# Will this change to a Trainium2 kernel pass its check?

The kernel runs 3 model parts in a row (whispe, codegen350, persimmon) on the 8 cores of one Trainium2 chip. It is written with Tile and Bass and kept as a source tree under src/, which a build step joins into one file. The check builds it, runs it in the instruction-level simulator with the race detector on, and compares the outputs with a reference. The source before the change passes.

## The change

~~~diff
--- a/src/codegen350/plan.py
+++ b/src/codegen350/plan.py
@@ -5,16 +5,17 @@
 from src.common.heads import PITCH
 STAGES = ["codegen350.enter", "codegen350.qkv", "codegen350.attend", "codegen350.up", "codegen350.down", "codegen350.finish"]
 ENTER, QKV, ATTEND, UP, DOWN, FINISH = STAGES
+EARLY = "whispe.out"
 BUFS = [
     Buf("codegen350.ln.raw", (ROWS, 2, 6), F32, ENTER, ENTER),
     Buf("codegen350.ln.mv", (ROWS, 6), F32, ENTER, ENTER),
     Buf("codegen350.n", (ROWS, WIDTH), BF16, ENTER, ENTER),
     Buf("codegen350.own", (P, KT, ROWS), BF16, ENTER, QKV),
     Buf("codegen350.h", (P, CORES, KT, ROWS), BF16, ENTER, DOWN),
-    Buf("codegen350.angles", (P, 2, TILES, ROT // 2), BF16, ENTER, ENTER),
-    Buf("codegen350.turned", (ROT // 2, 2, TOKENS), BF16, ENTER, ENTER),
-    Buf("codegen350.cos", (P, TOKENS), BF16, ENTER, DOWN),
-    Buf("codegen350.sin", (P, TOKENS), BF16, ENTER, DOWN),
+    Buf("codegen350.angles", (P, 2, TILES, ROT // 2), BF16, EARLY, EARLY),
+    Buf("codegen350.turned", (ROT // 2, 2, TOKENS), BF16, EARLY, EARLY),
+    Buf("codegen350.cos", (P, TOKENS), BF16, EARLY, DOWN),
+    Buf("codegen350.sin", (P, TOKENS), BF16, EARLY, DOWN),
     Buf("codegen350.byc", (P, TOKENS), BF16, QKV, DOWN, 2),
     Buf("codegen350.bys", (P, TOKENS), BF16, QKV, DOWN, 2),
     Buf("codegen350.flat", (P, TOKENS), BF16, QKV, QKV),
--- a/src/common/consts.py
+++ b/src/common/consts.py
@@ -52,11 +52,13 @@
         rest = (np.arange(P) % HEAD >= ROT).astype(np.float32)[:, None]
         table = nc.inline_tensor(np.concatenate([PARTS[n]() for n in REST] + [rest], axis=1), name="const_table")
         raw, self.tile, self.rest = kit.sb("consts.raw"), kit.sb("consts"), kit.sb("rest")
-        kit.stream.fetch(raw, [(raw[:], table[:, :])], nc.scalar)
-        nc.gpsimd.tensor_copy(self.tile[:], raw[:, :WIDE])
-        nc.gpsimd.tensor_copy(self.rest[:], raw[:, WIDE:])
+        kit.stream.fetch(raw, [(raw[:], table[:, :])], nc.sync)
+        self.raw = raw
         at = 0
         for name, n in REST.items():
             setattr(self, name, self.tile[:, at : at + n])
             at += n
+    def cast_rest(self, kit):
+        kit.nc.gpsimd.tensor_copy(self.tile[:], self.raw[:, :WIDE])
+        kit.nc.gpsimd.tensor_copy(self.rest[:], self.raw[:, WIDE:])
 
--- a/src/common/exchange.py
+++ b/src/common/exchange.py
@@ -1,4 +1,5 @@
 from src.common.dims import GROUPS
+from src.common.order import wait_for
 class Channel:
     def __init__(self, kit, outs, sems, stream=None):
         self.kit = kit
@@ -9,12 +10,14 @@
         return self
     def __exit__(self, *args):
         return self.guard.__exit__(*args)
-    def _send(self, dst, src, **how):
+    def _send(self, dst, src, gate=None, **how):
         sem = self.free.pop(0)
         inc = self.cc.remote_dma_broadcast_einops(dst, src, remote_sem=sem, **how)
+        if gate is not None:
+            wait_for(self.kit, self.cc.last_trigger, gate, "the DMA engines are another exchange's")
         return self.cc.wait_inc(sem, inc, acquire=[dst])
-    def gather(self, dst, src, pattern):
-        return self._send(dst, src, repeat=pattern)
+    def gather(self, dst, src, pattern, gate=None):
+        return self._send(dst, src, gate, repeat=pattern)
     def swap(self, dst, src, pattern):
         return self._send(dst, src, rearrange=pattern)
 def gather(kit, dst, src, pattern, stream=None):
--- a/src/common/norms.py
+++ b/src/common/norms.py
@@ -8,8 +8,21 @@
     nc.vector.bn_aggr(mv[lo:hi, 0:2], raw[lo:hi])
     nc.vector.tensor_scalar(col(2), col(1), EPS, None, ALU.add)
     nc.vector.tensor_scalar(col(3), col(0), -1.0, None, ALU.mult)
-    nc.gpsimd.tensor_tensor(col(4), col(2), kit.consts.power[lo:hi, :], ALU.pow)
-    nc.gpsimd.tensor_tensor(col(5), col(3), col(4), ALU.mult)
+    return root(kit, mv, lo, hi)
+def stats_act(kit, name, x, junk, lo, hi):
+    nc = kit.nc
+    mv, n = kit.sb(name + ".mv"), x.shape[1]
+    col = lambda i: mv[lo:hi, i : i + 1]
+    nc.scalar.activation(junk, x, ACTF.Identity, accum_out=col(0))
+    nc.gpsimd.tensor_scalar(col(3), col(0), -1.0 / n, None, ALU.mult)
+    nc.scalar.activation(junk, x, ACTF.Square, bias=col(3), accum_out=col(1))
+    nc.gpsimd.tensor_scalar(col(2), col(1), 1.0 / n, EPS, ALU.mult, ALU.add)
+    nc.gpsimd.tensor_scalar(col(0), col(3), -1.0, None, ALU.mult)
+    return root(kit, mv, lo, hi)
+def root(kit, mv, lo, hi):
+    col = lambda i: mv[lo:hi, i : i + 1]
+    kit.nc.gpsimd.tensor_tensor(col(4), col(2), kit.consts.power[lo:hi, :], ALU.pow)
+    kit.nc.gpsimd.tensor_tensor(col(5), col(3), col(4), ALU.mult)
     return col(0), col(4), col(5)
 def halves(x):
     return [x[:, c : c + COLS] for c in range(0, x.shape[1], COLS)]
--- a/src/common/vecs.py
+++ b/src/common/vecs.py
@@ -1,27 +1,26 @@
 from src.common.arena import Buf
 from src.common.dims import BF16, F32, P
-def bufs(first, last):
-    return [Buf("rows", (P, P), BF16, first, first), Buf("cols", (P, P), F32, first, last), Buf("cols16", (P, P), BF16, first, last)]
+def bufs(group, first, last):
+    return [Buf(f"{group}.rows", (P, P), BF16, first, first), Buf(f"{group}.cols", (P, P), F32, first, last), Buf(f"{group}.cols16", (P, P), BF16, first, last)]
 class Vecs:
-    def __init__(self, kit, names):
-        self.kit, self.at, n = kit, {}, 0
+    def __init__(self, kit, group, names):
+        self.kit, self.group, self.at, self.n = kit, group, {}, 0
         for name in names:
             count = kit.ins[name].shape[0] // P
-            self.at[name] = (n, count)
-            n += count
-        assert n <= P
-        self.n = n
-    def load(self):
-        self.rows = self.kit.sb("rows")
+            self.at[name] = (self.n, count)
+            self.n += count
+        assert self.n <= P
+    def load(self, queue):
+        self.rows = self.kit.sb(f"{self.group}.rows")
         pairs = []
         for name, (at, count) in self.at.items():
             pairs.append((self.rows[at : at + count, :], self.kit.ins[name].rearrange("(r c) -> r c", c=P)))
-        self.kit.stream.fetch(self.rows, pairs, self.kit.nc.scalar)
-    def turn(self, eye, bank):
+        self.kit.stream.fetch(self.rows, pairs, queue)
+    def turn(self, bank):
         nc, n = self.kit.nc, self.n
         ps = self.kit.ps("vecs.turn", [bank], (P, P), dtype=BF16)
-        nc.tensor.transpose(ps[:, :n], self.rows[:n, :], eye[:n, :n])
-        self.cols, self.cols16 = self.kit.sb("cols"), self.kit.sb("cols16")
+        nc.tensor.transpose(ps[:, :n], self.rows[:n, :], self.kit.consts.eye[:n, :n])
+        self.cols, self.cols16 = self.kit.sb(f"{self.group}.cols"), self.kit.sb(f"{self.group}.cols16")
         nc.vector.tensor_copy(self.cols[:, :n], ps[:, :n])
         nc.vector.tensor_copy(self.cols16[:, :n], ps[:, :n])
     def col(self, name, k=0):
@@ -34,4 +33,13 @@
     def col16(self, name, k=0):
         at, _ = self.at[name]
         return self.cols16[:, at + k : at + k + 1]
+class Groups:
+    def __init__(self, groups):
+        self.home = {name: g for g in groups for name in g.at}
+    def col(self, name, k=0):
+        return self.home[name].col(name, k)
+    def span(self, name):
+        return self.home[name].span(name)
+    def col16(self, name, k=0):
+        return self.home[name].col16(name, k)
 
--- a/src/persimmon/enter.py
+++ b/src/persimmon/enter.py
@@ -4,11 +4,6 @@
 from src.common.norms import center, center_act, stats
 from src.persimmon.config import IN
 FLIP = (6, 7)
-def load(kit):
-    live = kit.live
-    live.y1 = kit.sb("y1")
-    kit.nc.gpsimd.memset(live.y1[0:OWN, WIDTH:IN], 0.0)
-    kit.nc.sync.dma_start(out=live.y1[2 * OWN : 2 * OWN + 1, :], in_=kit.ins["persimmon_b_down"].rearrange("(o c) -> o c", o=1))
 def run(kit):
     nc, live = kit.nc, kit.live
     lo, hi = OWN, 2 * OWN
--- a/src/schedule.py
+++ b/src/schedule.py
@@ -1,4 +1,5 @@
 from contextlib import ExitStack
+from concourse import mybir
 from src.codegen350 import angles, plan as plan2
 from src.codegen350 import attend as attend2, config as config2, down as down2, enter as enter2, finish as finish2, qkv as qkv2, up as up2
 from src.common import consts, softmax, stream, vecs
@@ -7,12 +8,13 @@
 from src.common.exchange import Channel
 from src.common.kit import Kit
 from src.persimmon import config as config3, down as down3, enter as enter3, finish as finish3, merge, plan as plan3, up as up3
-from src.whispe import attend, config, ffn, finish, norm_a, out_proj, plan, qkv
+from src.whispe import attend, begin, config, ffn, finish, out_proj, plan
 STAGES = plan.STAGES + plan2.STAGES + plan3.STAGES
 FIRST, LAST = STAGES[0], STAGES[-1]
 SHARED = [
     *consts.bufs(FIRST, LAST),
-    *vecs.bufs(FIRST, LAST),
+    *vecs.bufs("vecs1", FIRST, plan.FFN),
+    *vecs.bufs("vecs2", FIRST, LAST),
     Buf("y0", (config.ROWS + 1, WIDTH), BF16, FIRST, plan2.FINISH),
     Buf("y0all", (config.ROWS, CORES, WIDTH), BF16, plan2.ENTER, plan2.DOWN),
     Buf("y1", (config2.ROWS + 1, config3.IN), BF16, FIRST, LAST),
@@ -28,33 +30,23 @@
         second(kit)
         third(kit)
 def first(kit):
-    ins = kit.ins
-    kit.consts = consts.Consts(kit)
-    norm_a.load(kit)
-    kit.vecs = vecs.Vecs(kit, config.COLUMNS + config2.COLUMNS + config3.COLUMNS)
-    kit.vecs.load()
-    kit.stream.pump(1)
-    kit.consts.load_rest(kit)
-    kit.live.b_v = kit.sb("whispe.b_v")
-    kit.nc.scalar.dma_start(out=kit.live.b_v[:], in_=ins["whispe_b_v"][:].partition_broadcast(128))
-    softmax.prepare(kit, "whispe", kit.nc.gpsimd.memset)
-    kit.stream.pump(4)
-    kit.vecs.turn(kit.consts.eye, 0)
-    for part in range(2):
-        norm_a.run(kit, part)
-        qkv.run(kit, part)
-    out_proj.load(kit)
-    finish.load(kit)
-    enter3.load(kit)
-    kit.stream.pump(5)
+    tc, engines = kit.tc, mybir.EngineType
+    groups = [vecs.Vecs(kit, "vecs1", config.COLUMNS), vecs.Vecs(kit, "vecs2", config2.COLUMNS + config3.COLUMNS)]
+    kit.vecs = vecs.Groups(groups)
+    with tc.manual_schedule(engines={engines.SP, engines.PE, engines.Activation, engines.DVE, engines.Pool}):
+        kit.consts = consts.Consts(kit)
+        begin.loads(kit, *groups)
+        begin.run(kit, groups[0])
+        kit.consts.cast_rest(kit)
+        groups[1].turn(0)
     attend.run(kit)
+    angles.load(kit)
     out_proj.residual(kit)
     out_proj.run(kit)
     kit.stream.pump(9, gate=kit.live.gate1)
-    angles.load(kit)
     out_proj.keep(kit)
+    angles.run(kit, (2, 3))
     ffn.run(kit)
-    angles.run(kit, (2, 3))
     kit.stream.pump(3)
 def second(kit):
     live = kit.live
@@ -62,9 +54,9 @@
     live.mix, live.hid, live.got = kit.sb("codegen350.mix"), kit.sb("codegen350.hid"), {}
     enter2.run(kit)
     finish.run(kit)
-    finish.store(kit)
     qkv2.turned(kit, qkv2.K, (0, 1))
     kit.stream.pump(8, gate=live.gate2)
+    finish.store(kit, live.gate2)
     qkv2.turned(kit, qkv2.Q, (1,))
     qkv2.values(kit)
     attend2.scores(kit, 1)
--- /dev/null
+++ b/src/whispe/begin.py
@@ -0,0 +1,35 @@
+from src.common import softmax
+from src.whispe import norm_a, out_proj, qkv
+from src.whispe.config import BLOCKS, TILES
+def loads(kit, first, rest):
+    nc = kit.nc
+    norm_a.load(kit)
+    first.load(nc.sync)
+    kit.stream.pump(1)
+    b_v = kit.live.b_v = kit.sb("whispe.b_v")
+    kit.stream.fetch(b_v, [(b_v[:], kit.ins["whispe_b_v"][:].partition_broadcast(128))], nc.sync)
+    kit.consts.load_rest(kit)
+    rest.load(nc.sync)
+    kit.stream.pump(2)
+    out_proj.load(kit)
+    kit.stream.pump(7)
+def run(kit, first):
+    nc = kit.nc
+    softmax.prepare(kit, "whispe", nc.vector.memset)
+    cols, banks = {}, {}
+    for t in range(TILES + 1):
+        if t < TILES:
+            cols[t] = norm_a.sums(kit, t)
+        if t == 1:
+            first.turn(0)
+        if t > 0:
+            j = (t - 1) // norm_a.PER
+            if (t - 1) % norm_a.PER == 0:
+                banks[j] = norm_a.banks_of(kit, j)
+            norm_a.flip(kit, t - 1, cols[t - 1], banks[j])
+        if t > 1 and t % norm_a.PER == 0:
+            norm_a.put(kit, j, banks[j])
+        if t > 2 and t % norm_a.PER == 1:
+            qkv.run(kit, j - 1)
+    qkv.run(kit, BLOCKS - 1)
+
--- a/src/whispe/config.py
+++ b/src/whispe/config.py
@@ -4,7 +4,6 @@
 BLOCKS = TOKENS // BLOCK
 ROWS = BLOCKS * OWN
 TILES = TOKENS // P
-PART = 3 * P
 HIDDEN = 4096
 CHUNK = 512
 CHUNKS = HIDDEN // CHUNK
--- a/src/whispe/finish.py
+++ b/src/whispe/finish.py
@@ -1,16 +1,14 @@
 from src.common.dims import BLOCK, COLS, CORES, OWN
-from src.common.exchange import gather
+from src.common.exchange import Channel
 from src.whispe.config import BLOCKS, ROWS
-def load(kit):
-    kit.live.y0 = kit.sb("y0")
-    kit.nc.sync.dma_start(out=kit.live.y0[ROWS : ROWS + 1, :], in_=kit.ins["codegen350_b_down"].rearrange("(o c) -> o c", o=1))
 def run(kit):
     nc, live = kit.nc, kit.live
     nc.scalar.copy(live.y0[:ROWS, :COLS], live.down[0][:])
     nc.vector.tensor_copy(live.y0[:ROWS, COLS:], live.down[1][:])
-def store(kit):
+def store(kit, gate):
     every = kit.sb("y0all")
-    gather(kit, every[:], kit.live.y0[:ROWS, :], "R p c -> S p R c", stream="out")
+    with Channel(kit, [every[:]], 1, stream="out") as channel:
+        channel.gather(every[:], kit.live.y0[:ROWS, :], "R p c -> S p R c", gate)
     out = kit.outs[0]
     for j in range(BLOCKS):
         rows = out[j * BLOCK : (j + 1) * BLOCK, :].rearrange("(r i) c -> i r c", r=CORES)
--- a/src/whispe/norm_a.py
+++ b/src/whispe/norm_a.py
@@ -1,29 +1,33 @@
-from src.common.dims import ACTF, ALU, BF16, KT, P
-from src.common.norms import center, halves, stats
-from src.whispe.config import PART, TILES
-PER = PART // P
+from src.common.dims import ACTF, ALU, BF16, BLOCK, KT, P
+from src.common.norms import center, center_act, halves, stats, stats_act
+from src.whispe.config import TILES
+PER = BLOCK // P
+BANKS = ((4, 5), (6, 7))
+ON_ACT = (1, 3)
 def load(kit):
     x, nc = kit.ins["whispe_x"], kit.nc
-    kit.live.x = []
-    for t in range(TILES):
-        tile = kit.sb("whispe.x")
+    kit.live.x = [kit.sb("whispe.x") for _ in range(TILES)]
+    for t, tile in enumerate(kit.live.x):
         kit.stream.fetch(tile, [(tile[:], x[t * P : (t + 1) * P, :])], nc.scalar if t % 2 else nc.sync)
-        kit.live.x.append(tile)
     kit.live.h = kit.sb("whispe.h")
-def run(kit, part):
+def sums(kit, t):
+    x = kit.live.x[t]
+    if t in ON_ACT:
+        return stats_act(kit, "whispe.ln", x[:], kit.sb("whispe.n")[:], 0, P)
+    return stats(kit, "whispe.ln", halves(x[:]), 0, P)
+def flip(kit, t, cols, banks):
+    nc, n = kit.nc, kit.sb("whispe.n")
+    (center_act if t in ON_ACT else center)(kit, n[:], kit.live.x[t][:], cols)
+    for k in range(KT):
+        nc.tensor.transpose(banks[k // 4][:, k % 4, t % PER * P : (t % PER + 1) * P], n[:, k * P : (k + 1) * P], kit.consts.eye)
+def banks_of(kit, j):
+    return [kit.ps("whispe.turn", [b], (P, 4, BLOCK), dtype=BF16) for b in BANKS[j % 2]]
+def put(kit, j, banks):
     nc, live = kit.nc, kit.live
-    pair = [kit.ps("whispe.turn", [4 + b], (P, 2, PART), dtype=BF16) for b in range(KT // 2)]
-    for i in range(PER):
-        t = part * PER + i
-        cols = stats(kit, "whispe.ln", halves(live.x[t][:]), 0, P)
-        n = kit.sb("whispe.n")
-        center(kit, n[:], live.x[t][:], cols)
-        for k in range(KT):
-            nc.tensor.transpose(pair[k // 2][:, k % 2, i * P : (i + 1) * P], n[:, k * P : (k + 1) * P], kit.consts.eye)
     for k in range(KT):
-        out, src = live.h[:, k, part * PART : (part + 1) * PART], pair[k // 2][:, k % 2, :]
+        out, src = live.h[:, k, j * BLOCK : (j + 1) * BLOCK], banks[k // 4][:, k % 4, :]
         g, b = kit.vecs.col("whispe_g_a", k), kit.vecs.col("whispe_b_a", k)
-        if k // 2 == 3:
+        if k // 4:
             nc.vector.tensor_scalar(out, src, g, b, ALU.mult, ALU.add)
         else:
             nc.scalar.activation(out, src, ACTF.Identity, bias=b, scale=g)
--- a/src/whispe/out_proj.py
+++ b/src/whispe/out_proj.py
@@ -7,11 +7,15 @@
 def load(kit):
     nc, live = kit.nc, kit.live
     live.xo, live.hi, live.lo = kit.sb("whispe.xo"), kit.sb("whispe.hi"), kit.sb("whispe.lo")
+    live.y0, live.y1 = kit.sb("y0"), kit.sb("y1")
     pid = nc.sync.partition_id()
-    for j in range(BLOCKS):
-        nc.sync.dma_start(out=live.xo[j * OWN : (j + 1) * OWN, :], in_=kit.ins["whispe_x"][bass.ds(pid * OWN + j * BLOCK, OWN), :])
-    for tile, name in ((live.xo, "whispe_b_o"), (live.hi, "whispe_b_down")):
-        nc.sync.dma_start(out=tile[ROWS : ROWS + 1, :], in_=kit.ins[name].rearrange("(o c) -> o c", o=1))
+    row = lambda name: kit.ins[name].rearrange("(o c) -> o c", o=1)
+    pairs = [(live.xo[j * OWN : (j + 1) * OWN, :], kit.ins["whispe_x"][bass.ds(pid * OWN + j * BLOCK, OWN), :]) for j in range(BLOCKS)]
+    kit.stream.fetch(live.xo, pairs + [(live.xo[ROWS : ROWS + 1, :], row("whispe_b_o"))], nc.sync)
+    kit.stream.fetch(live.hi, [(live.hi[ROWS : ROWS + 1, :], row("whispe_b_down"))], nc.sync)
+    kit.stream.fetch(live.y0, [(live.y0[ROWS : ROWS + 1, :], row("codegen350_b_down"))], nc.sync)
+    kit.stream.fetch(live.y1, [(live.y1[2 * OWN : 2 * OWN + 1, :], row("persimmon_b_down"))], nc.sync)
+    nc.vector.memset(live.y1[0:OWN, WIDTH:], 0.0)
 def residual(kit):
     nc, live = kit.nc, kit.live
     live.out = [kit.ps("whispe.o", [b], (ROWS, COLS)) for b in OUT]
--- a/src/whispe/plan.py
+++ b/src/whispe/plan.py
@@ -6,7 +6,7 @@
 NORM, QKV, ATTEND, OUT, FFN, FINISH = STAGES
 BUFS = [
     Buf("whispe.x", (P, WIDTH), BF16, NORM, NORM, TILES),
-    Buf("whispe.n", (P, WIDTH), BF16, NORM, NORM, 3),
+    Buf("whispe.n", (P, WIDTH), BF16, NORM, NORM, 4),
     Buf("whispe.ln.raw", (P, 2, 6), F32, NORM, NORM, TILES),
     Buf("whispe.ln.mv", (P, 6), F32, NORM, NORM, TILES),
     Buf("whispe.h", (P, KT, TOKENS), BF16, NORM, QKV),
--- a/src/whispe/qkv.py
+++ b/src/whispe/qkv.py
@@ -1,24 +1,20 @@
-from src.common.dims import ACTF, ALU, HEAD, KT, P
+from src.common.dims import ACTF, ALU, BLOCK, HEAD, KT, P
 from src.common.softmax import ROWS
-from src.whispe.config import PART, TOKENS
 BANKS = (0, 1, 2, 3)
-def run(kit, part):
+def run(kit, j):
     nc, live = kit.nc, kit.live
     w = kit.stream.get("whispe.qkv")
     weight = lambda i, k: w[:, (i * KT + k) * P : (i * KT + k + 1) * P]
-    span = slice(part * PART, (part + 1) * PART)
+    span = slice(j * BLOCK, (j + 1) * BLOCK)
     for i, (dst, bias) in enumerate(((live.q, "whispe_b_q"), (live.k, "whispe_b_k"))):
-        ps = kit.ps("whispe.proj", BANKS, (P, PART))
+        ps = kit.ps("whispe.proj", BANKS, (P, BLOCK))
         for k in range(KT):
             nc.tensor.matmul(ps[:], lhsT=weight(i, k), rhs=live.h[:, k, span], start=k == 0, stop=k == KT - 1)
         col = kit.vecs.col(bias)
-        for h, (lo, hi) in enumerate(ROWS):
-            if i == 0:
-                nc.scalar.activation(dst[h][lo:hi, span], ps[lo:hi, :], ACTF.Identity, bias=col[lo:hi, :])
-            else:
-                nc.vector.tensor_scalar(dst[h][lo:hi, span], ps[lo:hi, :], col[lo:hi, :], None, ALU.add)
-    for i in range(PART // P):
-        t = part * (PART // P) + i
+        (alo, ahi), (blo, bhi) = ROWS
+        nc.scalar.activation(dst[0][alo:ahi, span], ps[alo:ahi, :], ACTF.Identity, bias=col[alo:ahi, :])
+        nc.vector.tensor_scalar(dst[1][blo:bhi, span], ps[blo:bhi, :], col[blo:bhi, :], None, ALU.add)
+    for t in range(BLOCK // P * j, BLOCK // P * (j + 1)):
         ps = kit.ps("whispe.proj", BANKS, (P, 2, HEAD))
         for k in range(KT):
             nc.tensor.matmul(ps[:], lhsT=live.h[:, k, t * P : (t + 1) * P], rhs=weight(2, k), start=k == 0, stop=k == KT - 1)
~~~

## Review

The diff puts the opening part of first() in src/schedule.py, up to attend.run, under one manual schedule and places angles.load before out_proj.residual and angles.run before ffn.run. Which order, pumps, gates and tile stages does the unchanged src/schedule.py set around these calls?

~~~text
$ cat -n src/schedule.py | sed -n '1,80p'
1	from contextlib import ExitStack
2	from src.codegen350 import angles, plan as plan2
3	from src.codegen350 import attend as attend2, config as config2, down as down2, enter as enter2, finish as finish2, qkv as qkv2, up as up2
4	from src.common import consts, softmax, stream, vecs
5	from src.common.arena import Buf
6	from src.common.dims import BF16, COLS, CORES, WIDTH
7	from src.common.exchange import Channel
8	from src.common.kit import Kit
9	from src.persimmon import config as config3, down as down3, enter as enter3, finish as finish3, merge, plan as plan3, up as up3
10	from src.whispe import attend, config, ffn, finish, norm_a, out_proj, plan, qkv
11	STAGES = plan.STAGES + plan2.STAGES + plan3.STAGES
12	FIRST, LAST = STAGES[0], STAGES[-1]
13	SHARED = [
14	    *consts.bufs(FIRST, LAST),
15	    *vecs.bufs(FIRST, LAST),
16	    Buf("y0", (config.ROWS + 1, WIDTH), BF16, FIRST, plan2.FINISH),
17	    Buf("y0all", (config.ROWS, CORES, WIDTH), BF16, plan2.ENTER, plan2.DOWN),
18	    Buf("y1", (config2.ROWS + 1, config3.IN), BF16, FIRST, LAST),
19	    Buf("y1all", (config2.ROWS, CORES, WIDTH), BF16, plan3.ENTER, LAST),
20	]
21	def run(tc, ins, outs):
22	    with ExitStack() as stack:
23	        loads = config.loads(ins) + config2.loads(ins) + config3.loads(ins)
24	        bufs = SHARED + stream.bufs(loads, FIRST) + plan.BUFS + plan2.BUFS + plan3.BUFS
25	        kit = Kit(tc, ins, outs, bufs, STAGES, loads)
26	        kit.arena.open(stack)
27	        first(kit)
28	        second(kit)
29	        third(kit)
30	def first(kit):
31	    ins = kit.ins
32	    kit.consts = consts.Consts(kit)
33	    norm_a.load(kit)
34	    kit.vecs = vecs.Vecs(kit, config.COLUMNS + config2.COLUMNS + config3.COLUMNS)
35	    kit.vecs.load()
36	    kit.stream.pump(1)
37	    kit.consts.load_rest(kit)
38	    kit.live.b_v = kit.sb("whispe.b_v")
39	    kit.nc.scalar.dma_start(out=kit.live.b_v[:], in_=ins["whispe_b_v"][:].partition_broadcast(128))
40	    softmax.prepare(kit, "whispe", kit.nc.gpsimd.memset)
41	    kit.stream.pump(4)
42	    kit.vecs.turn(kit.consts.eye, 0)
43	    for part in range(2):
44	        norm_a.run(kit, part)
45	        qkv.run(kit, part)
46	    out_proj.load(kit)
47	    finish.load(kit)
48	    enter3.load(kit)
49	    kit.stream.pump(5)
50	    attend.run(kit)
51	    out_proj.residual(kit)
52	    out_proj.run(kit)
53	    kit.stream.pump(9, gate=kit.live.gate1)
54	    angles.load(kit)
55	    out_proj.keep(kit)
56	    ffn.run(kit)
57	    angles.run(kit, (2, 3))
58	    kit.stream.pump(3)
59	def second(kit):
60	    live = kit.live
61	    softmax.prepare(kit, "codegen350", kit.nc.gpsimd.memset)
62	    live.mix, live.hid, live.got = kit.sb("codegen350.mix"), kit.sb("codegen350.hid"), {}
63	    enter2.run(kit)
64	    finish.run(kit)
65	    finish.store(kit)
66	    qkv2.turned(kit, qkv2.K, (0, 1))
67	    kit.stream.pump(8, gate=live.gate2)
68	    qkv2.turned(kit, qkv2.Q, (1,))
69	    qkv2.values(kit)
70	    attend2.scores(kit, 1)
71	    qkv2.turned(kit, qkv2.Q, (0,))
72	    attend2.weigh(kit, 1)
73	    attend2.scores(kit, 0)
74	    attend2.weigh(kit, 0)
75	    up2.run(kit, 1)
76	    down2.run(kit, 1)
77	    merge.run(kit)
78	    up2.run(kit, 0)
79	    finish2.run(kit, 1)
80	    enter3.run(kit)
~~~

The old order is pumps 1, 4, 5 in first(), then 9 gated on live.gate1, with angles.load after that pump. The diff sends constants and vectors through kit.stream.fetch; src/schedule.py line 4 imports stream. What queues, semaphores and counts do fetch, pump and gate use?

~~~text
$ cat -n src/common/stream.py | sed -n '1,80p'
1	from dataclasses import dataclass
2	from src.common.arena import Buf
3	from src.common.dims import BF16, P
4	from src.common.order import wait_for
5	SLOT = 4096
6	SLOTS = 16
7	SEMS = 12
8	TICKS = 16
9	@dataclass
10	class Load:
11	    name: str
12	    last: str
13	    views: list
14	def bufs(loads, first):
15	    return [Buf(f"ring{s}", (P, SLOT), BF16, first, loads[s::SLOTS][-1].last) for s in range(SLOTS)]
16	class Stream:
17	    def __init__(self, kit, loads):
18	        self.kit, self.slots, self.loads, self.next, self.ring = kit, {}, loads, 0, 0
19	        self.sems = [kit.tc.alloc_semaphore(f"stream{i}") for i in range(SEMS)]
20	    def fetch(self, tile, pairs, queue, gate=None):
21	        sem = self.sems[self.ring % SEMS]
22	        self.ring += 1
23	        with self.kit.tc.tile_critical(name="fetch", done={(sem, TICKS * len(pairs)): [tile[:]]}) as section:
24	            for out, view in pairs:
25	                queue.dma_start(out=out, in_=view).then_inc(sem, TICKS)
26	        if gate is not None:
27	            wait_for(self.kit, section, gate, "the exchange has the DMA engines")
28	    def pump(self, count, gate=None):
29	        for load in self.loads[self.next : self.next + count]:
30	            slot, at, pairs = self.kit.arena.take(f"ring{self.next % SLOTS}"), 0, []
31	            for view in load.views:
32	                n = 1
33	                for x in view.shape[1:]:
34	                    n *= x
35	                dst = slot[:, at : at + n]
36	                if len(view.shape) == 3:
37	                    dst = dst.rearrange("p (a b) -> p a b", a=view.shape[1])
38	                pairs.append((dst, view))
39	                at += n
40	            assert at <= SLOT, load.name
41	            self.fetch(slot, pairs, self.kit.nc.sync, gate)
42	            gate = None
43	            self.slots[load.name] = slot
44	            self.next += 1
45	    def get(self, name):
46	        return self.slots[name]
~~~

The schedule lines showed Kit taking SHARED, the ring buffers and the three plans, whose stages the diff changes for codegen350.cos, sin, angles and turned. How does src/common/arena.py, imported at line 5, place a buffer and separate its stages from its neighbours?

~~~text
$ cat -n src/common/arena.py | sed -n '1,80p'
1	from dataclasses import dataclass
2	from math import prod
3	from src.common.dims import BANK, BF16, F32
4	LIMIT = 204 * 1024
5	@dataclass(frozen=True)
6	class Buf:
7	    name: str
8	    shape: tuple
9	    dtype: object
10	    first: str
11	    last: str
12	    count: int = 1
13	    @property
14	    def bytes(self):
15	        size = prod(self.shape[1:]) * (2 if self.dtype is BF16 else 4)
16	        return -(-size // 32) * 32
17	def plan(bufs, stages):
18	    at = {s: i for i, s in enumerate(stages)}
19	    slots = [(b, i) for b in bufs for i in range(b.count)]
20	    slots.sort(key=lambda x: (-(at[x[0].last] - at[x[0].first] + 1) * x[0].bytes, x[0].name, x[1]))
21	    placed, out = [], {}
22	    for b, i in slots:
23	        lo, hi = at[b.first], at[b.last]
24	        assert lo <= hi, b
25	        taken = sorted((o, o + n) for o, n, l, h in placed if l <= hi and lo <= h)
26	        off = 0
27	        for s, e in taken:
28	            if off + b.bytes <= s:
29	                break
30	            off = max(off, e)
31	        placed.append((off, b.bytes, lo, hi))
32	        out[b.name, i] = off
33	    top = max(o + n for o, n, _, _ in placed)
34	    assert top <= LIMIT, f"the plan needs {top} bytes per partition"
35	    return out
36	class Arena:
37	    def __init__(self, tc, bufs, stages):
38	        self.bufs = {b.name: b for b in bufs}
39	        assert len(self.bufs) == len(bufs)
40	        self.offsets = plan(bufs, stages)
41	        self.turn = {}
42	        self.tc = tc
43	    def open(self, stack):
44	        self.sbuf = stack.enter_context(self.tc.sbuf_pool(name="arena", bufs=1))
45	        self.psum = stack.enter_context(self.tc.psum_pool(name="banks", bufs=1))
46	        return self
47	    def take(self, name):
48	        b = self.bufs[name]
49	        n = self.turn[name] = self.turn.get(name, -1) + 1
50	        return self.sbuf.tile(list(b.shape), b.dtype, name=f"{name}_{n}".replace(".", "_"), offset=self.offsets[name, n % b.count])
51	    def bank(self, name, index, shape, dtype=F32):
52	        n = self.turn[name] = self.turn.get(name, -1) + 1
53	        return self.psum.tile(list(shape), dtype, name=f"{name}_{n}".replace(".", "_"), offset=index * BANK)
54	    def turn_of(self, name, banks, shape, dtype=F32):
55	        n = self.turn.get(name, -1) + 1
56	        return self.bank(name, banks[n % len(banks)], shape, dtype)
~~~

The diff moves angles.load(kit) before out_proj.residual and angles.run before ffn.run in src/schedule.py. Which tiles, PSUM banks, engines and queues do load and run of src/codegen350/angles.py use?

~~~text
$ cat -n src/codegen350/angles.py | sed -n '1,50p'
1	from src.codegen350.config import TILES, TOKENS
2	from src.common.consts import ROT
3	from src.common.dims import ACTF, BF16, P
4	N = ROT // 2
5	def load(kit):
6	    kit.live.angles = kit.sb("codegen350.angles")
7	    for i, name in enumerate(("cos", "sin")):
8	        kit.nc.sync.dma_start(out=kit.live.angles[:, i], in_=kit.ins["codegen350_" + name].rearrange("(a p) i -> p a i", p=P))
9	def run(kit, banks):
10	    nc, live = kit.nc, kit.live
11	    flat = kit.sb("codegen350.turned")
12	    for i, name in enumerate(("cos", "sin")):
13	        ps = kit.ps("codegen350.turn", banks[:1], (N, TOKENS), dtype=BF16)
14	        for a in range(TILES):
15	            nc.tensor.transpose(ps[:, a * P : (a + 1) * P], live.angles[:, i, a, :], kit.consts.eye)
16	        nc.vector.tensor_copy(flat[:, i, :], ps[:])
17	        wide = kit.ps("codegen350.spread", banks[1:], (P, TOKENS))
18	        nc.tensor.matmul(wide[:], lhsT=kit.consts.spread[:N, :], rhs=flat[:, i, :], start=True, stop=True)
19	        out = kit.sb("codegen350." + name)
20	        bias = kit.consts.rest[:] if name == "cos" else 0.0
21	        nc.scalar.activation(out[:], wide[:], ACTF.Identity, bias=bias)
22	        setattr(live, name, out)
~~~

Each fetch is one section on one of 12 rotating semaphores, plan() shares offsets between disjoint stages, and angles.run reads live.angles, consts and banks 2 and 3. The diff delays consts.raw and vecs2.rows past qkv.run: which stages and counts do the whispe tiles in src/whispe/plan.py have?

~~~text
$ cat -n src/whispe/plan.py | sed -n '1,50p'
1	from src.common.arena import Buf
2	from src.common.dims import BF16, BLOCK, CORES, F32, KT, P, WIDTH
3	from src.common.heads import PITCH
4	from src.whispe.config import ROWS, TILES, TOKENS
5	STAGES = ["whispe.norm", "whispe.qkv", "whispe.attend", "whispe.out", "whispe.ffn", "whispe.finish"]
6	NORM, QKV, ATTEND, OUT, FFN, FINISH = STAGES
7	BUFS = [
8	    Buf("whispe.x", (P, WIDTH), BF16, NORM, NORM, TILES),
9	    Buf("whispe.n", (P, WIDTH), BF16, NORM, NORM, 3),
10	    Buf("whispe.ln.raw", (P, 2, 6), F32, NORM, NORM, TILES),
11	    Buf("whispe.ln.mv", (P, 6), F32, NORM, NORM, TILES),
12	    Buf("whispe.h", (P, KT, TOKENS), BF16, NORM, QKV),
13	    Buf("whispe.b_v", (P, P), BF16, NORM, QKV),
14	    *[Buf(f"whispe.{x}{h}", (P, TOKENS), BF16, NORM, ATTEND) for x in "qk" for h in range(2)],
15	    Buf("whispe.v", (P, TILES, 2, PITCH), BF16, NORM, ATTEND),
16	    Buf("whispe.neg", (P, 2), BF16, ATTEND, ATTEND, 6),
17	    Buf("whispe.p", (P, 2, BLOCK), BF16, ATTEND, ATTEND, 12),
18	    Buf("whispe.rec", (P, 2, 1), F32, ATTEND, ATTEND, 4),
19	    Buf("whispe.rows", (P, 2, P), BF16, ATTEND, ATTEND, 2),
20	    Buf("whispe.mix", (P, CORES, ROWS), BF16, ATTEND, OUT),
21	    Buf("whispe.mixed", (P, CORES, ROWS), BF16, ATTEND, OUT),
22	    Buf("whispe.xo", (ROWS + 1, WIDTH), BF16, NORM, OUT),
23	    Buf("whispe.hi", (ROWS + 1, WIDTH), BF16, NORM, FFN),
24	    Buf("whispe.lo", (ROWS, WIDTH), BF16, NORM, FFN),
25	    Buf("whispe.lnm.raw", (ROWS, 2, 6), F32, OUT, OUT),
26	    Buf("whispe.lnm.mv", (ROWS, 6), F32, OUT, OUT),
27	    Buf("whispe.n2", (ROWS, WIDTH), BF16, OUT, OUT),
28	    Buf("whispe.h2", (P, KT, ROWS), BF16, OUT, FFN),
29	    Buf("whispe.hid", (P, 4, ROWS), BF16, FFN, FFN, 3),
30	]
~~~

Hazards so far: codegen350.angles now ends at whispe.out, consts.raw is read later, and fetches rotate twelve semaphores. What stages and reads do consts.raw, consts and rest have in src/common/consts.py, which the diff changes?

~~~text
$ cat -n src/common/consts.py | sed -n '1,64p'
1	import numpy as np
2	from src.common.arena import Buf
3	from src.common.dims import BF16, CORES, F32, HALF, HEAD, OWN, P
4	MASKED = -(2.0**100)
5	ROT = 32
6	def _pick(n):
7	    out = np.zeros((P, n), np.float32)
8	    out[:n] = np.eye(n)
9	    out[n] = 1.0
10	    return out
11	def _turn():
12	    out = np.zeros((P, P), np.float32)
13	    for m in range(P):
14	        if m % HEAD < ROT:
15	            out[m ^ 1, m] = 1.0 if m % 2 else -1.0
16	    return out
17	def _spread():
18	    out = np.zeros((P, P), np.float32)
19	    for m in range(P):
20	        if m % HEAD < ROT:
21	            out[m % HEAD // 2, m] = 1.0
22	    return out
23	def _fold():
24	    out = np.zeros((P, 2, OWN), np.float32)
25	    for c in range(CORES):
26	        for r in range(HALF):
27	            out[c * HALF + r, 0, r] = out[c * HALF + r, 1, HALF + r] = 1.0
28	    return out.reshape(P, 2 * OWN)
29	def _mask():
30	    return np.where(np.arange(P)[:, None] >= np.arange(P)[None, :], 0.0, MASKED).astype(np.float32)
31	PARTS = {"eye": lambda: np.eye(P, dtype=np.float32), "pick3": lambda: _pick(3 * OWN), "pick2": lambda: _pick(2 * OWN)}
32	PARTS |= {"turn": _turn, "mask": _mask, "spread": _spread, "fold": _fold}
33	WIDTHS = {"eye": P, "pick3": 3 * OWN, "pick2": 2 * OWN, "turn": P, "mask": P, "spread": P, "fold": 2 * OWN}
34	REST = {n: w for n, w in WIDTHS.items() if n != "eye"}
35	WIDE = sum(REST.values())
36	def bufs(first, last):
37	    out = [Buf("eye.raw", (P, P), F32, first, first), Buf("consts.raw", (P, WIDE + 1), F32, first, first)]
38	    out += [Buf("eye", (P, P), BF16, first, last), Buf("consts", (P, WIDE), BF16, first, last)]
39	    return out + [Buf("rest", (P, 1), F32, first, last), Buf("ones", (P, P), BF16, first, last), Buf("power", (P, 1), F32, first, last)]
40	class Consts:
41	    def __init__(self, kit):
42	        nc = kit.nc
43	        raw, tile = kit.sb("eye.raw"), kit.sb("eye")
44	        kit.stream.fetch(raw, [(raw[:], nc.inline_tensor(PARTS["eye"](), name="eye_table")[:, :])], nc.scalar)
45	        nc.gpsimd.tensor_copy(tile[:], raw[:])
46	        self.eye = tile[:]
47	        self.ones, self.power = kit.sb("ones"), kit.sb("power")
48	        nc.vector.memset(self.ones[:], 1.0)
49	        nc.vector.memset(self.power[:], -0.5)
50	    def load_rest(self, kit):
51	        nc = kit.nc
52	        rest = (np.arange(P) % HEAD >= ROT).astype(np.float32)[:, None]
53	        table = nc.inline_tensor(np.concatenate([PARTS[n]() for n in REST] + [rest], axis=1), name="const_table")
54	        raw, self.tile, self.rest = kit.sb("consts.raw"), kit.sb("consts"), kit.sb("rest")
55	        kit.stream.fetch(raw, [(raw[:], table[:, :])], nc.scalar)
56	        nc.gpsimd.tensor_copy(self.tile[:], raw[:, :WIDE])
57	        nc.gpsimd.tensor_copy(self.rest[:], raw[:, WIDE:])
58	        at = 0
59	        for name, n in REST.items():
60	            setattr(self, name, self.tile[:, at : at + n])
61	            at += n
~~~

The schedule places angles.load, keep and ffn around each other. Where does each whispe file take kit.sb, kit.ps, a gate, or issue a DMA on a queue?

~~~text
$ grep -rnE 'kit\.sb\(|kit\.ps\(|arena\.|gate|wait_for|dma_start|Channel\(|gather\(' src/whispe
src/whispe/norm_a.py:9:        tile = kit.sb("whispe.x")
src/whispe/norm_a.py:12:    kit.live.h = kit.sb("whispe.h")
src/whispe/norm_a.py:15:    pair = [kit.ps("whispe.turn", [4 + b], (P, 2, PART), dtype=BF16) for b in range(KT // 2)]
src/whispe/norm_a.py:19:        n = kit.sb("whispe.n")
src/whispe/finish.py:5:    kit.live.y0 = kit.sb("y0")
src/whispe/finish.py:6:    kit.nc.sync.dma_start(out=kit.live.y0[ROWS : ROWS + 1, :], in_=kit.ins["codegen350_b_down"].rearrange("(o c) -> o c", o=1))
src/whispe/finish.py:12:    every = kit.sb("y0all")
src/whispe/finish.py:13:    gather(kit, every[:], kit.live.y0[:ROWS, :], "R p c -> S p R c", stream="out")
src/whispe/finish.py:17:        kit.nc.sync.dma_start(out=rows, in_=every[j * OWN : (j + 1) * OWN, :, :])
src/whispe/ffn.py:8:    ps, hid = kit.ps("whispe.up", UP, (P, PER, ROWS)), kit.sb("whispe.hid")
src/whispe/ffn.py:24:    live.down = [kit.ps("whispe.down", [b], (ROWS, COLS)) for b in DOWN]
src/whispe/out_proj.py:9:    live.xo, live.hi, live.lo = kit.sb("whispe.xo"), kit.sb("whispe.hi"), kit.sb("whispe.lo")
src/whispe/out_proj.py:12:        nc.sync.dma_start(out=live.xo[j * OWN : (j + 1) * OWN, :], in_=kit.ins["whispe_x"][bass.ds(pid * OWN + j * BLOCK, OWN), :])
src/whispe/out_proj.py:14:        nc.sync.dma_start(out=tile[ROWS : ROWS + 1, :], in_=kit.ins[name].rearrange("(o c) -> o c", o=1))
src/whispe/out_proj.py:17:    live.out = [kit.ps("whispe.o", [b], (ROWS, COLS)) for b in OUT]
src/whispe/out_proj.py:28:            live.gate1 = mm if n == k == 0 else live.gate1
src/whispe/out_proj.py:30:    n2 = kit.sb("whispe.n2")
src/whispe/out_proj.py:34:    live.h2 = kit.sb("whispe.h2")
src/whispe/attend.py:9:    live.mix, live.mixed = kit.sb("whispe.mix"), kit.sb("whispe.mixed")
src/whispe/qkv.py:11:        ps = kit.ps("whispe.proj", BANKS, (P, PART))
src/whispe/qkv.py:22:        ps = kit.ps("whispe.proj", BANKS, (P, 2, HEAD))
~~~

The plan gives whispe.x and consts.raw the NORM stage, and angles ends at OUT; taking order matters still. Stream semaphores are reused after 12 fetches. Which library lines define tile_critical, its done argument and the waits for a reused semaphore?

~~~text
$ grep -rnE 'tile_critical|manual_schedule|done=|done:|reused? .*sem|sem.*reus' lib/concourse
(library or docs, not printed)
~~~

The order of takes and PSUM use is still open. What bank constants, tile takes, Channel uses and gates appear across common and the codegen350 package that angles, finish.store and vecs touch?

~~~text
$ grep -rnE 'wait_for|gate[12]?|Channel\(|^[A-Z][A-Z, ]* = \(|"codegen350\.(cos|sin|angles|turned)|tile_critical|alloc_semaphore|remote_sem|y0all|y0\b|manual_schedule|^(TOKENS|TILES|BLOCK|OWN|P|KT|WIDTH|TURN|OUT|DOWN|UP|COLS|BANK)\b' src
src/schedule.py:16:    Buf("y0", (config.ROWS + 1, WIDTH), BF16, FIRST, plan2.FINISH),
src/schedule.py:17:    Buf("y0all", (config.ROWS, CORES, WIDTH), BF16, plan2.ENTER, plan2.DOWN),
src/schedule.py:53:    kit.stream.pump(9, gate=kit.live.gate1)
src/schedule.py:67:    kit.stream.pump(8, gate=live.gate2)
src/schedule.py:91:    with Channel(kit, finish3.begin(kit), chunks + 2) as channel:
src/common/dims.py:2:P = 128
src/common/dims.py:5:BLOCK = 256
src/common/dims.py:6:OWN = BLOCK // CORES
src/common/dims.py:8:WIDTH = 1024
src/common/dims.py:9:KT = WIDTH // P
src/common/dims.py:11:COLS = 512
src/common/dims.py:12:BANK = 2048
src/common/dims.py:18:AXES = ("core_a", "core_b", "hbm")
src/common/stream.py:4:from src.common.order import wait_for
src/common/stream.py:19:        self.sems = [kit.tc.alloc_semaphore(f"stream{i}") for i in range(SEMS)]
src/common/stream.py:20:    def fetch(self, tile, pairs, queue, gate=None):
src/common/stream.py:23:        with self.kit.tc.tile_critical(name="fetch", done={(sem, TICKS * len(pairs)): [tile[:]]}) as section:
src/common/stream.py:26:        if gate is not None:
src/common/stream.py:27:            wait_for(self.kit, section, gate, "the exchange has the DMA engines")
src/common/stream.py:28:    def pump(self, count, gate=None):
src/common/stream.py:41:            self.fetch(slot, pairs, self.kit.nc.sync, gate)
src/common/stream.py:42:            gate = None
src/common/order.py:6:def wait_for(kit, later, earlier, reason):
src/common/exchange.py:14:        inc = self.cc.remote_dma_broadcast_einops(dst, src, remote_sem=sem, **how)
src/common/exchange.py:21:    with Channel(kit, [dst], 1, stream) as ch:
src/common/exchange.py:24:    with Channel(kit, [dst], 1, stream) as ch:
src/common/softmax.py:3:ROWS = ((0, HEAD), (HEAD, P))
src/common/softmax.py:4:EXTRA = (HEAD, 0)
src/common/softmax.py:6:    kit.nc.vector.tensor_reduce(out, scores, axis=mybir.AxisListType.X, op=ALU.max, negate=True)
src/whispe/config.py:3:TOKENS = 768
src/whispe/config.py:6:TILES = TOKENS // P
src/whispe/finish.py:5:    kit.live.y0 = kit.sb("y0")
src/whispe/finish.py:6:    kit.nc.sync.dma_start(out=kit.live.y0[ROWS : ROWS + 1, :], in_=kit.ins["codegen350_b_down"].rearrange("(o c) -> o c", o=1))
src/whispe/finish.py:9:    nc.scalar.copy(live.y0[:ROWS, :COLS], live.down[0][:])
src/whispe/finish.py:10:    nc.vector.tensor_copy(live.y0[:ROWS, COLS:], live.down[1][:])
src/whispe/finish.py:12:    every = kit.sb("y0all")
src/whispe/finish.py:13:    gather(kit, every[:], kit.live.y0[:ROWS, :], "R p c -> S p R c", stream="out")
src/whispe/ffn.py:3:UP, DOWN = (4, 5), (6, 7)
src/whispe/out_proj.py:6:OUT, FLIP = (0, 1), (2, 3)
src/whispe/out_proj.py:28:            live.gate1 = mm if n == k == 0 else live.gate1
(63 lines in all)
~~~

The searches pointed to tile_critical at line 849 and manual_schedule at 667 of lib/concourse/tile_rust.pyi. They showed no rule for done. Hazard: more than twelve fetches now precede the readers in begin.loads. Who waits and what counts apply when a done semaphore is used again?

~~~text
$ cat -n lib/concourse/tile_rust.pyi | sed -n '836,905p'
(library or docs, not printed)
~~~

Which stages, ring ends and takes of angles, cos and sin appear in the codegen350 package?

~~~text
$ grep -rnE 'Buf\(|Load\(|gate2|kit\.sb\(.codegen350\.(h|n|own)|live\.(cos|sin|angles)|^(ROWS|TOKENS|TILES|HIDDEN)' src/codegen350
src/codegen350/angles.py:6:    kit.live.angles = kit.sb("codegen350.angles")
src/codegen350/angles.py:8:        kit.nc.sync.dma_start(out=kit.live.angles[:, i], in_=kit.ins["codegen350_" + name].rearrange("(a p) i -> p a i", p=P))
src/codegen350/angles.py:15:            nc.tensor.transpose(ps[:, a * P : (a + 1) * P], live.angles[:, i, a, :], kit.consts.eye)
src/codegen350/config.py:3:TOKENS = 512
src/codegen350/config.py:5:ROWS = BLOCKS * OWN
src/codegen350/config.py:6:TILES = TOKENS // P
src/codegen350/config.py:7:HIDDEN = 512
src/codegen350/config.py:16:        Load("codegen350.qkvo", "codegen350.down", [k_tiles("w_q"), k_tiles("w_k"), k_tiles("w_v"), k_tiles("w_o")]),
src/codegen350/config.py:17:        Load("codegen350.up", "codegen350.down", [k_tiles("w_up")]),
src/codegen350/config.py:18:        Load("codegen350.down", "codegen350.down", [k_tiles("w_down")]),
src/codegen350/plan.py:9:    Buf("codegen350.ln.raw", (ROWS, 2, 6), F32, ENTER, ENTER),
src/codegen350/plan.py:10:    Buf("codegen350.ln.mv", (ROWS, 6), F32, ENTER, ENTER),
src/codegen350/plan.py:11:    Buf("codegen350.n", (ROWS, WIDTH), BF16, ENTER, ENTER),
src/codegen350/plan.py:12:    Buf("codegen350.own", (P, KT, ROWS), BF16, ENTER, QKV),
src/codegen350/plan.py:13:    Buf("codegen350.h", (P, CORES, KT, ROWS), BF16, ENTER, DOWN),
src/codegen350/plan.py:14:    Buf("codegen350.angles", (P, 2, TILES, ROT // 2), BF16, ENTER, ENTER),
src/codegen350/plan.py:15:    Buf("codegen350.turned", (ROT // 2, 2, TOKENS), BF16, ENTER, ENTER),
src/codegen350/plan.py:16:    Buf("codegen350.cos", (P, TOKENS), BF16, ENTER, DOWN),
src/codegen350/plan.py:17:    Buf("codegen350.sin", (P, TOKENS), BF16, ENTER, DOWN),
src/codegen350/plan.py:18:    Buf("codegen350.byc", (P, TOKENS), BF16, QKV, DOWN, 2),
src/codegen350/plan.py:19:    Buf("codegen350.bys", (P, TOKENS), BF16, QKV, DOWN, 2),
src/codegen350/plan.py:20:    Buf("codegen350.flat", (P, TOKENS), BF16, QKV, QKV),
src/codegen350/plan.py:21:    *[Buf(f"codegen350.{x}{h}", (P, TOKENS), BF16, ENTER, DOWN) for x in "qk" for h in range(2)],
src/codegen350/plan.py:22:    Buf("codegen350.v", (P, TILES, 2, PITCH), BF16, ENTER, DOWN),
src/codegen350/plan.py:23:    Buf("codegen350.neg", (P, 2), BF16, ATTEND, DOWN, 4),
src/codegen350/plan.py:24:    Buf("codegen350.p", (P, 2, BLOCK), BF16, ATTEND, DOWN, 6),
src/codegen350/plan.py:25:    Buf("codegen350.rec", (P, 2, 1), F32, ATTEND, DOWN, 4),
src/codegen350/plan.py:26:    Buf("codegen350.rows", (P, 2, P), BF16, ATTEND, DOWN, 2),
src/codegen350/plan.py:27:    Buf("codegen350.mix", (P, BLOCKS, BLOCK), BF16, ATTEND, DOWN),
src/codegen350/plan.py:28:    Buf("codegen350.hid", (P, HT, BLOCKS, BLOCK), BF16, UP, DOWN),
src/codegen350/plan.py:29:    Buf("codegen350.part", (P, 2, WIDTH), BF16, DOWN, FINISH, 2),
src/codegen350/plan.py:30:    Buf("codegen350.got", (P, 2, WIDTH), BF16, DOWN, FINISH, 2),
src/codegen350/enter.py:11:    n = kit.sb("codegen350.n")
src/codegen350/enter.py:15:    own = kit.sb("codegen350.own")
src/codegen350/enter.py:17:    live.hg = kit.sb("codegen350.h")
src/codegen350/qkv.py:13:    kit.live.gate2 = mm
src/codegen350/qkv.py:22:    nc.vector.tensor_tensor(byc[:, :n], ps[:], live.cos[:, span], ALU.mult)
src/codegen350/qkv.py:23:    nc.vector.tensor_tensor(bys[:, :n], ps[:], live.sin[:, span], ALU.mult)
~~~

Lines 849 to 855 gave only the signature of tile_critical, so reuse stays undecided. The plan keeps codegen350.cos and sin to DOWN, past their reads at qkv.py:22-23. The diff also uses manual_schedule, accum_out and last_trigger: what do the pages state on done, reuse of its semaphore, section order and accum_out?

~~~text
$ grep -rnE 'done=|`done`|accum_out|last_trigger|manual_schedule' docs
(library or docs, not printed)
~~~

docs/trainium-docs/programming-models/02-tile.md says that done values count from a section's entry and that sections may share a semaphore; manual order keeps Tile's data waits. Those lines did not show accum_out in detail or the definition of last_trigger. No cycle or overlap was found on the lines read. Does the changed kernel pass?

## Verdict

1. The change reorders first(), computes some statistics on the scalar engine, moves the angle work earlier and gates the y0 store.
2. Arena: plan() in arena.py:17-35 separates buffers whose stages meet. angles.load follows attend.run; angles.run follows keep and precedes ffn.run. EARLY, whispe.out, covers angles and turned; cos and sin last to DOWN, past qkv.py:22-23. Closed.
3. consts.raw and vecs2.rows are read later, but beside whispe tiles of stage NORM; attend's tiles are taken after the manual schedule block. Closed.
4. Semaphores: stream.py rotates 12, and more fetches now precede their readers. The Tile page counts done values from section entry and lets sections share a semaphore. Its detailed rule was not read; a race is unlikely.
5. Manual order: the loads stand before the computation, and put(j) precedes qkv.run(j). The y1 memset is written after the y1 fetch. No backward wait was found.
6. PSUM: a (4, 256) BF16 tile is 4*256*2 = 2048 bytes, one BANK. Its banks are 4 to 7, projection uses 0 to 3. The angles use 2 and 3, ffn 4 to 7. Closed.
7. The store gate is an earlier matmul, qkv.py:13. Channel's handshake and last_trigger were not read, so this stays open, as do accum_out, the whole plan's byte limit and out_proj's imports.
8. Semaphore reuse weighs most; it likely holds, so the kernel likely passes.

Forecast: passes.

## The check

~~~text
tile_stack_whispe_codegen350_persimmon.py: 39 modules, 1177 lines
Relative error of output 0 in the simulator: 3.338e-03
Relative error of output 1 in the simulator: 4.806e-03
Relative error of output 2 in the simulator: 5.596e-03
1 passed
~~~

## What the pass rests on

The check passed with errors of at most 5.596e-03 and no race report, yet does not show why. The earlier search pointed to lines 140 to 165 of docs/trainium-docs/programming-models/02-tile.md. What must the done count cover, and how do sections that share a semaphore stay apart?

~~~text
$ cat -n docs/trainium-docs/programming-models/02-tile.md | sed -n '136,178p'
(library or docs, not printed)
~~~

The Tile page says of a semaphore listed in done= that a later section's increment is held back until the section before it has reached its full count (increments from other cores are not held back), and that later code which depends on what the body does with a listed tile waits for that tile's value. That settles reuse of the 12 semaphores. What does the check report if the full value stays listed but the tile counts as finished at 16?

The value TICKS * len(pairs) at src/common/stream.py:23 makes later accesses to a tile wait for every DMA of its fetch. The change puts whispe.xo and two vector groups on sections with several pairs. The patch keeps the full value listed, so the count for later sections stays true, but lists the tile at TICKS, one DMA's share. A section with one pair keeps its value. Readers of multi-pair tiles should then start while later DMAs still write, with nothing ordering them, and the race detector should report it.

~~~diff
--- a/src/common/stream.py
+++ b/src/common/stream.py
@@ -20,7 +20,7 @@
     def fetch(self, tile, pairs, queue, gate=None):
         sem = self.sems[self.ring % SEMS]
         self.ring += 1
-        with self.kit.tc.tile_critical(name="fetch", done={(sem, TICKS * len(pairs)): [tile[:]]}) as section:
+        with self.kit.tc.tile_critical(name="fetch", done={(sem, TICKS * len(pairs)): [], (sem, TICKS): [tile[:]]}) as section:
             for out, view in pairs:
                 queue.dma_start(out=out, in_=view).then_inc(sem, TICKS)
         if gate is not None:
~~~

The kernel should build, then fail in the simulator with a data race (RaceCondition) between a DMA write of a multi-pair fetch and a reader of its tile, likely a vecs rows tile or ring slot.

~~~text
tile_stack_whispe_codegen350_persimmon.py: 39 modules, 1177 lines
E   concourse.bass_interp.WorkerRaceCondition: Worker process crashed during simulation: 1 (exit code 1), 2 (exit code 1), 4 (exit code 1), 5 (exit code 1), 6 (exit code 1), 7 (exit code 1), 8 (exit code 1)
E   Worker 1 raised bass_rust.SemaphoreRace: PE (I-2848) waits for semaphore $108 stream7 >= 16, which can be met by SP (I-147) (incremented it to 16) and also by SP (I-150) (incremented it to 64): on hardware the wait may pass after either.
E   (The other workers' errors are in this exception's `raised`, and on stderr.)
1 failed
~~~

## Why

The changed kernel passed. In src/common/stream.py, fetch lists each tile at TICKS * len(pairs), the sum of its DMAs' increments. The try listed the tile at TICKS and kept the full value without tiles, and the check failed: PE waited for stream7 >= 16, which SP's I-147 (to 16) and I-150 (to 64) could both meet. That bears out the listed total; the runs do not isolate the new load order, the earlier angle work or the gated store.

The try's forecast slipped in naming a data race (RaceCondition); worker 1 raised a SemaphoreRace.

With each fetched tile listed at the total of its fetch's increments, the source before the change and the changed kernel passed; with multi-pair tiles listed at one DMA's share, the check failed.

Read before the verdict: src/schedule.py:1-80, src/common/stream.py:1-80, src/common/arena.py:1-80, src/codegen350/angles.py:1-50, src/whispe/plan.py:1-50, src/common/consts.py:1-64, lib/concourse/tile_rust.pyi:836-905.
